# Will this change to a Trainium2 kernel pass its check?

The kernel runs 3 model parts in a row (unet, mamba780, pythia1b) on the 8 cores of one Trainium2 chip. It is written with Tile and Bass and kept as a source tree under src/, which a build step joins into one file. The check builds it, runs it in the instruction-level simulator with the race detector on, and compares the outputs with a reference. The source before the change passes.

## The change

~~~diff
--- a/src/pythia/prep.py
+++ b/src/pythia/prep.py
@@ -1,5 +1,6 @@
 from src.common.kernel import ACT, ALU, BF
 from src.common.stream import RING, TURN, ring
+from src.common.warm import warm
 from src.pythia.config import CHUNKS, COS, NROWS, ROT, ROWS, SCALE, SIN, TOK
 from src.pythia.plan import L_KP
 NVEC = len(ROWS) + 4
@@ -26,7 +27,7 @@
     v.wait_ge(dv, 3)
     v.scalar_tensor_tensor(rot[:, 0:32], eye[0:64, 32:64], sin[0:64], rot[:, 0:32], ALU.mult, ALU.add).then_inc(dv, 1)
     v.scalar_tensor_tensor(rot[:, 32:64], eye[0:64, 0:32], sin[0:64], rot[:, 32:64], ALU.mult, ALU.add).then_inc(dv, 1)
-def keys(k, banks):
+def keys(k, banks, spare):
     s, pe, a, kp, ka = k.sb, k.pe, k.act, k.sem("pk.pe"), k.sem("pk.ac")
     pe.wait_ge(ring(k, L_KP), TURN * (L_KP // RING + 1))
     for g in range(6):
@@ -36,6 +37,7 @@
         for i in range(8):
             mm = pe.transpose(bank[:, 128 * i : 128 * i + 128], s["kp"][:, b0 + i, 128 * m : 128 * m + 128], s["eye_bf"][:])
         mm.then_inc(kp, 1)
+        warm(k, 3, spare)
         a.wait_ge(kp, g + 1)
         a.activation(s["kT"][:, m, b0 : b0 + 8].rearrange("p b s -> p (b s)"), bank, ACT.Copy, scale=SCALE).then_inc(ka, 1)
 def gains(k):
--- a/src/schedule.py
+++ b/src/schedule.py
@@ -19,14 +19,14 @@
     load.late_dmas(k)
     k.act.wait_ge(arrival(k, 0, "B"), 16)
     prep.dmas(k)
-    warm(k, 12, k.ps[7])
+    warm(k, 22, k.ps[7])
     conv.convolve1(k)
     after_gather(k, 0)
     stream.issue(k, unet.L_C2 + 1, weights[unet.L_C2 + 1 : unet.L_K])
     conv.block2(k)
     after_gather(k, 1)
     stream.issue(k, unet.L_K, weights[unet.L_K :])
-    warm(k, 12, k.ps[0])
+    warm(k, 20, k.ps[0])
     conv.convolve2(k)
     conv.block3(k)
     p_prep.dmas(k)
@@ -36,7 +36,7 @@
     stream.issue(k, pythia.L_KP, pythia.early(k))
     prep.columns(k, k.ps[7])
     prep.diagonals(k)
-    warm(k, 14, k.ps[5])
+    warm(k, 18, k.ps[5])
     attention.run(k)
     conv.send(k, 3, "gB", 256)
     prep.gains(k)
@@ -45,7 +45,7 @@
     warm(k, 14, k.ps[5])
     output.project(k)
     p_prep.columns(k, k.ps[5])
-    p_prep.keys(k, (k.ps[0], k.ps[1]))
+    p_prep.keys(k, (k.ps[0], k.ps[1]), k.ps[7])
 def mamba_stream(k, y0):
     after_gather(k, 4)
     output.own_rows(k, y0)
@@ -121,7 +121,6 @@
         gate.turn(k, c, out)
     rows.squares_send(k)
     p_prep.gains(k)
-    warm(k, 5, k.ps[7])
 def pythia_layer(k, y1):
     b = k.ps
     load_table(k, SQRT)
--- a/src/unet/attention.py
+++ b/src/unet/attention.py
@@ -106,8 +106,7 @@
     v.tensor_tensor(s[h][:], mixed, s[rec][:], ALU.mult).then_inc(k.sem("un.h"), 1)
 def run(k):
     load_table(k, EXP_LN)
-    qkv.query(k)
-    qkv.key(k)
+    qkv.query_key(k)
     qkv.shared_query(k)
     qkv.evacuate(k)
     score(k, 0)
--- a/src/unet/qkv.py
+++ b/src/unet/qkv.py
@@ -6,24 +6,24 @@
 CUT = 256
 def loaded(k, i):
     k.pe.wait_ge(ring(k, i), TURN * (i // RING + 1))
-def query(k):
-    pe, w, g, bank = k.pe, k.sb["wq"], k.sb["gA"], k.ps[0]
-    def part(chunks, a, b, first, last):
+def query_key(k):
+    pe, g = k.pe, k.sb["gA"]
+    def part(bank, name, chunks, a, b, first, last):
         for ch in chunks:
-            mm = pe.matmul(bank[:, a:b], w[:, ch, 0:128], g[:, ch, COL + a : COL + b], start=(first and ch == 0), stop=(last and ch == 7), skip_group_check=True)
+            mm = pe.matmul(k.ps[bank][:, a:b], k.sb[name][:, ch, 0:128], g[:, ch, COL + a : COL + b], start=(first and ch == 0), stop=(last and ch == 7),
+                           skip_group_check=True)
         return mm
     loaded(k, L_Q)
+    loaded(k, L_K)
     pe.wait_ge(arrival(k, 2, "A"), 32)
-    part(range(8), 0, CUT, True, False)
+    part(0, "wq", range(8), 0, CUT, True, False)
+    part(1, "wk", range(8), 0, CUT, True, False)
     pe.wait_ge(arrival(k, 2, "F"), 64)
-    part((8, 9), 0, 512, False, False)
+    part(0, "wq", (8, 9), 0, 512, False, False)
+    part(1, "wk", (8, 9), 0, 512, False, False)
     pe.wait_ge(arrival(k, 2, "B"), 32)
-    part(range(8), CUT, 512, False, True).then_inc(k.sem("un.q1"), 1)
-def key(k):
-    loaded(k, L_K)
-    for ch in range(CHUNKS):
-        mm = k.pe.matmul(k.ps[1][:], k.sb["wk"][:, ch, 0:128], k.sb["gA"][:, ch, COL : COL + 512], start=(ch == 0), stop=(ch == 9))
-    mm.then_inc(k.sem("un.k1"), 1)
+    part(0, "wq", range(8), CUT, 512, False, True).then_inc(k.sem("un.q1"), 1)
+    part(1, "wk", range(8), CUT, 512, False, True).then_inc(k.sem("un.k1"), 1)
 def shared_query(k):
     loaded(k, L_QS)
     for ch in range(CHUNKS):
~~~

## Review

The diff merges query and key in src/unet/qkv.py, so banks k.ps[0] and k.ps[1] now fill in interleaved parts. This look reads the file before the change: which waits and semaphores govern the two banks, who evacuates them, and what do the later functions write?

~~~text
$ cat -n src/unet/qkv.py | sed -n '1,75p'
1	from src.common.exchange import arrival
2	from src.common.kernel import ACT, ALU
3	from src.common.stream import RING, TURN, ring
4	from src.unet.config import CHUNKS, COL
5	from src.unet.plan import L_K, L_KS, L_Q, L_QS, L_V, L_VS
6	CUT = 256
7	def loaded(k, i):
8	    k.pe.wait_ge(ring(k, i), TURN * (i // RING + 1))
9	def query(k):
10	    pe, w, g, bank = k.pe, k.sb["wq"], k.sb["gA"], k.ps[0]
11	    def part(chunks, a, b, first, last):
12	        for ch in chunks:
13	            mm = pe.matmul(bank[:, a:b], w[:, ch, 0:128], g[:, ch, COL + a : COL + b], start=(first and ch == 0), stop=(last and ch == 7), skip_group_check=True)
14	        return mm
15	    loaded(k, L_Q)
16	    pe.wait_ge(arrival(k, 2, "A"), 32)
17	    part(range(8), 0, CUT, True, False)
18	    pe.wait_ge(arrival(k, 2, "F"), 64)
19	    part((8, 9), 0, 512, False, False)
20	    pe.wait_ge(arrival(k, 2, "B"), 32)
21	    part(range(8), CUT, 512, False, True).then_inc(k.sem("un.q1"), 1)
22	def key(k):
23	    loaded(k, L_K)
24	    for ch in range(CHUNKS):
25	        mm = k.pe.matmul(k.ps[1][:], k.sb["wk"][:, ch, 0:128], k.sb["gA"][:, ch, COL : COL + 512], start=(ch == 0), stop=(ch == 9))
26	    mm.then_inc(k.sem("un.k1"), 1)
27	def shared_query(k):
28	    loaded(k, L_QS)
29	    for ch in range(CHUNKS):
30	        for half in range(2):
31	            at = COL + 256 * half
32	            mm = k.pe.matmul(k.ps[3][64 * half : 64 * half + 64, 0:256], k.sb["wq"][:, ch, 128:192], k.sb["gA"][:, ch, at : at + 256],
33	                             start=(ch == 0), stop=(ch == 9), tile_position=(0, 64 * half))
34	    mm.then_inc(k.sem("un.q2"), 1)
35	def shared_key(k):
36	    loaded(k, L_KS)
37	    for ch in range(CHUNKS):
38	        for half in (0, 64):
39	            mm = k.pe.matmul(k.ps[2][half : half + 64, :], k.sb["wk"][:, ch, 128:192], k.sb["gA"][:, ch, COL : COL + 512],
40	                             start=(ch == 0), stop=(ch == 9), tile_position=(0, half))
41	    mm.then_inc(k.sem("un.k2"), 1)
42	def value(k, blocks):
43	    loaded(k, L_V)
44	    loaded(k, L_VS)
45	    for t in blocks:
46	        out = k.ps[4 + t // 3][:, 160 * (t % 3) : 160 * (t % 3) + 160]
47	        for ch in range(CHUNKS):
48	            mm = k.pe.matmul(out, k.sb["gA"][:, ch, COL + 128 * t : COL + 128 * t + 128], k.sb["wv"][:, ch, :], start=(ch == 0), stop=(ch == 9))
49	        if t >= 2:
50	            mm.then_inc(k.sem("un.v"), 1)
51	def evacuate(k):
52	    s, a, v, qa, qd = k.sb, k.act, k.dve, k.sem("un.qa"), k.sem("un.qd")
53	    a.wait_ge(k.sem("in.dv"), 9)
54	    a.wait_ge(k.sem("un.q1"), 1)
55	    a.activation(s["q0"][:], k.ps[0][:], ACT.Identity, bias=s["bcol"][:, 0:1], scale=0.125).then_inc(qa, 1)
56	    a.wait_ge(k.sem("un.k2"), 1)
57	    a.activation(s["ks"][:], k.ps[2][:], ACT.Identity, bias=s["bcol"][:, 3:4]).then_inc(qa, 1)
58	    v.wait_ge(k.sem("un.k1"), 1)
59	    v.tensor_scalar(s["k0"][:], k.ps[1][:], s["bcol"][:, 2:3], None, ALU.add).then_inc(qd, 1)
60	    v.wait_ge(k.sem("un.q2"), 1)
61	    v.tensor_scalar(s["qs"][:], k.ps[3][:, 0:256], 0.125, s["bcol"][:, 1:2], ALU.mult, ALU.add).then_inc(qd, 1)
62	def evacuate_value(k):
63	    s, v = k.sb, k.dve
64	    v.wait_ge(k.sem("un.v"), 1)
65	    bias = s["bvb"][:].unsqueeze(1).to_broadcast([128, 3, 160])
66	    v.tensor_tensor(s["v0"][:, 0:3], k.ps[4][:, 0:480].rearrange("p (t c) -> p t c", t=3), bias, ALU.add)
67	    v.wait_ge(k.sem("un.v"), 2)
68	    v.tensor_tensor(s["v0"][:, 3], k.ps[5][:, 0:160], s["bvb"][:], ALU.add).then_inc(k.sem("un.qd"), 1)
~~~

The file showed that query waits on arrival(k, 2) "A", "F" and "B", and that evacuate reads k.ps[0] to k.ps[3] after un.q1, un.k2, un.k1 and un.q2. The diff also changes the warm calls of src/schedule.py: what stands before and after each of them, and which banks are named around them?

~~~text
$ cat -n src/schedule.py | sed -n '1,80p'
1	from src.common import arena, stream
2	from src.common.exchange import GAIN, PIECES, arrival, on_rank0_wait, sends_done
3	from src.common.kernel import BF
4	from src.common.warm import warm
5	from src.common.tables import EXP, GELU, SILU, SQRT, load_table
6	from src.mamba import conv as m_conv, decay, gate, norm, output as m_output, plan as mamba, prep, proj, rows, ssd
7	from src.pythia import attention as p_attention, ffn, norm as p_norm, output as p_output, plan as pythia, prep as p_prep, qkv as p_qkv
8	from src.unet import attention, conv, load, output, plan as unet
9	def after_gather(k, n):
10	    k.sp.wait_ge(arrival(k, n, "B"), 16 * (n // 2 + 1))
11	def unet_layer(k):
12	    load.dmas(k)
13	    weights = unet.loads(k)
14	    stream.issue(k, 0, weights[0 : unet.L_C2 + 1])
15	    load.turn(k)
16	    prep.columns_begin(k)
17	    prep.masks(k)
18	    conv.block1(k)
19	    load.late_dmas(k)
20	    k.act.wait_ge(arrival(k, 0, "B"), 16)
21	    prep.dmas(k)
22	    warm(k, 12, k.ps[7])
23	    conv.convolve1(k)
24	    after_gather(k, 0)
25	    stream.issue(k, unet.L_C2 + 1, weights[unet.L_C2 + 1 : unet.L_K])
26	    conv.block2(k)
27	    after_gather(k, 1)
28	    stream.issue(k, unet.L_K, weights[unet.L_K :])
29	    warm(k, 12, k.ps[0])
30	    conv.convolve2(k)
31	    conv.block3(k)
32	    p_prep.dmas(k)
33	    after_gather(k, 2)
34	    stream.issue(k, mamba.L_Z, mamba.loads(k))
35	    stream.issue(k, mamba.L_O, mamba.output_loads(k))
36	    stream.issue(k, pythia.L_KP, pythia.early(k))
37	    prep.columns(k, k.ps[7])
38	    prep.diagonals(k)
39	    warm(k, 14, k.ps[5])
40	    attention.run(k)
41	    conv.send(k, 3, "gB", 256)
42	    prep.gains(k)
43	    prep.repeats(k)
44	    k.pe.wait_ge(k.sem("un.h"), 8)
45	    warm(k, 14, k.ps[5])
46	    output.project(k)
47	    p_prep.columns(k, k.ps[5])
48	    p_prep.keys(k, (k.ps[0], k.ps[1]))
49	def mamba_stream(k, y0):
50	    after_gather(k, 4)
51	    output.own_rows(k, y0)
52	    stream.issue(k, pythia.L_K, pythia.resident(k, "kqvp"))
53	    stream.issue(k, pythia.L_UP0, pythia.up(k, 0))
54	    stream.issue(k, pythia.L_UP1, pythia.up(k, 1))
55	def mamba_layer(k, y0):
56	    b = k.ps
57	    k.pe.wait_ge(k.sem("pk.ac"), 6)
58	    output.turn_rows(k)
59	    norm.squares(k)
60	    proj.begin(k)
61	    proj.dt(k, b[0])
62	    norm.sums(k, b[7])
63	    proj.channels(k, b[3], 384)
64	    proj.channels(k, b[1], 768)
65	    decay.steps(k, b[0])
66	    decay.cumulate(k, b[0])
67	    decay.fades(k, 0, b[7])
68	    proj.channels(k, b[2], 896)
69	    decay.fades(k, 1, b[0])
70	    norm.spread(k, b[6])
71	    m_conv.pad(k)
72	    for x in (2, 0, 1):
73	        m_conv.scale(k, x)
74	    proj.channels(k, b[4], 512)
75	    decay.fades(k, 2, b[7])
76	    proj.channels(k, b[5], 640)
77	    decay.fades(k, 3, b[0])
78	    for x in (3, 4):
79	        m_conv.scale(k, x)
80	    m_conv.taps(k, 0)
~~~

In lines 1 to 80 the warm calls stand at lines 22, 29, 39 and 45, on k.ps[7], k.ps[0] and k.ps[5], with prep.columns on k.ps[7] at line 37. Banks 0, 5 and 7 may thus carry tiles at those moments. Which functions name k.ps[0], k.ps[1], k.ps[5], k.ps[7], or the banks aliased as b[7], over the whole of src/?

~~~text
$ grep -rnE 'ps\[[0157]\]|b\[7\]|warm\(|k\.ps\b *$|ps\[[^0-9]' src
src/mamba/ssd.py:23:    b4, b5, eye = k.ps[4][:].bitcast(BF), k.ps[5][:].bitcast(BF), s["eye_bf"]
src/mamba/ssd.py:36:    b4, b5 = k.ps[4][:].bitcast(BF), k.ps[5][:].bitcast(BF)
src/schedule.py:22:    warm(k, 12, k.ps[7])
src/schedule.py:29:    warm(k, 12, k.ps[0])
src/schedule.py:37:    prep.columns(k, k.ps[7])
src/schedule.py:39:    warm(k, 14, k.ps[5])
src/schedule.py:45:    warm(k, 14, k.ps[5])
src/schedule.py:47:    p_prep.columns(k, k.ps[5])
src/schedule.py:48:    p_prep.keys(k, (k.ps[0], k.ps[1]))
src/schedule.py:56:    b = k.ps
src/schedule.py:62:    norm.sums(k, b[7])
src/schedule.py:67:    decay.fades(k, 0, b[7])
src/schedule.py:75:    decay.fades(k, 2, b[7])
src/schedule.py:81:    decay.fades(k, 4, b[7])
src/schedule.py:94:    ssd.link(k, b[7])
src/schedule.py:104:    ssd.states(k, b[7], b[0])
src/schedule.py:108:    ssd.carried(k, 2, b[7])
src/schedule.py:115:    m_output.partial24(k, b[7])
src/schedule.py:124:    warm(k, 5, k.ps[7])
src/schedule.py:126:    b = k.ps
src/schedule.py:131:    m_output.sum24(k, b[6], b[7])
src/schedule.py:132:    p_norm.mean(k, b[7])
src/schedule.py:133:    p_norm.variance(k, b[7])
src/schedule.py:138:    p_qkv.project(k, 0, b[7])
src/schedule.py:141:    p_qkv.finish(k, (b[7], b[0], b[1]), b[2])
src/schedule.py:147:    p_attention.mix(k, b[7])
src/schedule.py:163:    p_output.rows(k, b[7])
src/common/warm.py:1:def warm(k, n, bank):
src/common/arena.py:25:        k.ps[i] = k.nc.alloc_psum_tensor(f"bank{i}", [P, 512], F32)
src/common/arena.py:31:        tiles = [t[:] for t in (*(k.sb[n] for n in sorted(k.sb.touched)), *(k.ps[i] for i in sorted(k.ps.touched)), *dram)]
src/unet/output.py:33:    bank, eye = k.ps[0][:].bitcast(BF), s["eye_bf"]
src/unet/conv.py:47:    wide, fold = k.ps[0][:].bitcast(BF)[:, 0:512], k.ps[1][:].bitcast(BF)[:, 0:128]
src/unet/conv.py:59:    convolve(k, 0, k.sb["wc1"], L_C1, k.sb["gA"], k.ps[4], k.ps[5], load.vectors)
src/unet/conv.py:62:    wide, fold = k.ps[4][:], k.ps[5][:, 0:128]
src/unet/attention.py:9:    lo, hi = (k.ps[b] for b in RING[t % 2])
src/unet/attention.py:28:        v.tensor_reduce(k.sb["negm"][:, head, col : col + 1], k.ps[bank][:], AXIS.X, ALU.max, negate=True).then_inc(k.sem("un.mx"), 1)
src/unet/attention.py:55:        mm = scores_t(k, k.ps[b], slice(0, 512), 64 * i, s["k0"][:, r], s["q0"][:], s["mrow"][:])
src/unet/attention.py:62:        a.activation(s["pt"][:, i, rt], k.ps[b][:], ACT.Exp).then_inc(ex, 1)
src/unet/attention.py:69:            bank, cols = k.ps[TURNED[pair][half]], slice(256 * rt, 256 * rt + 256)
src/unet/attention.py:74:        src = k.ps[TURNED[pair][half]][:].rearrange("p (r t) -> p r t", r=2)
(51 lines in all)
~~~

The lines of src/schedule.py place attention.run at line 40 after the warm call on k.ps[5] at line 39; the merged projection runs inside it. This look reads the caller named in the diff: in what order do the banks get read?

~~~text
$ cat -n src/unet/attention.py | sed -n '66,130p'
66	    for rt in range(2):
67	        for half in range(2):
68	            r = slice(256 * pair + 128 * rt, 256 * pair + 128 * rt + 128)
69	            bank, cols = k.ps[TURNED[pair][half]], slice(256 * rt, 256 * rt + 256)
70	            mm = scores_t(k, bank, cols, 64 * half, s["ks"][:, r], s["qs"][:], s["mrowc"][:])
71	    mm.then_inc(k.sem("un.st"), 1)
72	    a.wait_ge(k.sem("un.st"), 7 + pair)
73	    for half in range(2):
74	        src = k.ps[TURNED[pair][half]][:].rearrange("p (r t) -> p r t", r=2)
75	        a.activation(s["ptc"][:, 2 * pair : 2 * pair + 2, 256 * half : 256 * half + 256], src, ACT.Exp).then_inc(ex, 1)
76	def mix_own(k, rt):
77	    k.pe.wait_ge(k.sem("un.ex"), 2 * rt + 3 if rt < 3 else 10)
78	    if rt == 0:
79	        k.pe.wait_ge(k.sem("un.mx"), 12)
80	    for bank in (0, 1):
81	        for head in range(2):
82	            val = k.sb["ones_bf"][:, 0:64] if bank else k.sb["v0"][:, rt, 64 * head : 64 * head + 64]
83	            mm = k.pe.matmul(k.ps[bank][64 * head : 64 * head + 64, :], val, k.sb["pt"][:, head, rt], start=(rt == 0), stop=(rt == 3),
84	                             tile_position=(0, 64 * head))
85	    if rt == 3:
86	        mm.then_inc(k.sem("un.st"), 1)
87	def mix_shared(k):
88	    k.pe.wait_ge(k.sem("un.ex"), 14)
89	    for rt in range(4):
90	        for bank, val in ((6, k.sb["v0"][:, rt, 128:160]), (7, k.sb["ones_bf"][:, 0:32])):
91	            for j in range(4):
92	                mm = k.pe.matmul(k.ps[bank][32 * j : 32 * j + 32, 0:128], val, k.sb["ptc"][:, rt, 128 * j : 128 * j + 128],
93	                                 start=(rt == 0), stop=(rt == 3), tile_position=(0, 32 * j))
94	    mm.then_inc(k.sem("un.st"), 1)
95	def normalize(k, i):
96	    a, v, s = k.act, k.dve, k.sb
97	    rec, mixed, sums, h = (("rec0", k.ps[0][:], k.ps[1][:], "h0"), ("rec1", k.ps[6][:, 0:128], k.ps[7][:, 0:128], "h1"))[i]
98	    ln = k.sem("un.ln")
99	    a.wait_ge(k.sem("un.st"), 9 + i)
100	    a.activation(s[rec][:], sums, ACT.Ln).then_inc(ln, 1)
101	    a.wait_ge(ln, 1 + i)
102	    a.activation(s[rec][:], s[rec][:], ACT.Exp, scale=-1.0).then_inc(k.sem("un.nm"), 1)
103	    v.wait_ge(k.sem("un.nm"), 1 + i)
104	    if i == 0:
105	        v.wait_ge(k.sem("agl"), PIECES * 3)
106	    v.tensor_tensor(s[h][:], mixed, s[rec][:], ALU.mult).then_inc(k.sem("un.h"), 1)
107	def run(k):
108	    load_table(k, EXP_LN)
109	    qkv.query(k)
110	    qkv.key(k)
111	    qkv.shared_query(k)
112	    qkv.evacuate(k)
113	    score(k, 0)
114	    score(k, 1)
115	    qkv.shared_key(k)
116	    score(k, 2)
117	    qkv.value(k, (0, 1))
118	    score(k, 3)
119	    qkv.value(k, (2, 3))
120	    for t in range(4):
121	        maximum(k, t)
122	    qkv.evacuate_value(k)
123	    score(k, 4)
124	    minus_max(k, k.ps[0], ((0, 0, range(4)), (64, 1, range(4))), 8)
125	    k.act.wait_ge(k.sem("un.st"), 1)
126	    k.act.copy(k.sb["mrow"][:], k.ps[0][:]).then_inc(k.sem("un.ex"), 1)
127	    own(k, 0)
128	    own(k, 1)
129	    score(k, 5)
130	    maximum(k, 4)
~~~

attention.py showed that evacuate precedes score(k, 0), and that mix_shared writes k.ps[7] and normalize reads it before un.h. One hazard of the diff: the added warm calls in keys overwrite k.ps[7]. Which banks does output.project write, who evacuates them, and do the functions there wait for each other?

~~~text
$ cat -n src/unet/output.py | sed -n '1,60p'
1	from src.common.exchange import arrival, gather160, to_rank0
2	from src.common.kernel import ALU, BF
3	from src.common.stream import RING, TURN, ring
4	from src.unet.config import BO, CHUNKS, COL, MINE
5	from src.unet.plan import L_O
6	def project(k):
7	    pe, v, s, o, y, g, vec = k.pe, k.dve, k.sb, k.sem("un.o"), k.sem("un.y"), k.sb["gB"], k.sb["vec"]
8	    def part(chunks, a, b, first, last):
9	        for ch in chunks:
10	            mm = pe.matmul(k.ps[2][:, a:b], s["wo"][:, ch, 0:128], g[:, ch, COL + a : COL + b], start=(first and ch == 0), stop=(last and ch == 7), skip_group_check=True)
11	        return mm
12	    pe.wait_ge(ring(k, L_O), TURN * (L_O // RING + 1))
13	    pe.wait_ge(arrival(k, 3, "A"), 32)
14	    part(range(8), 0, 256, True, False)
15	    pe.wait_ge(arrival(k, 3, "F"), 64)
16	    part((8, 9), 0, 512, False, False)
17	    pe.wait_ge(arrival(k, 3, "B"), 32)
18	    part(range(8), 256, 512, False, True).then_inc(o, 1)
19	    for ch in range(CHUNKS):
20	        for j in range(4):
21	            at = COL + 128 * j
22	            mm = pe.matmul(k.ps[3][32 * j : 32 * j + 32, 0:128], s["wo"][:, ch, 128:160], g[:, ch, at : at + 128],
23	                           start=(ch == 0), stop=(ch == 9), tile_position=(0, 32 * j))
24	    mm.then_inc(o, 1)
25	    v.wait_ge(o, 1)
26	    v.scalar_tensor_tensor(s["x0"][:], k.ps[2][:], vec[:, BO, 0:1], s["xn0"][:], ALU.add, ALU.add).then_inc(y, 1)
27	    v.wait_ge(o, 2)
28	    v.scalar_tensor_tensor(s["x1"][:], k.ps[3][:, 0:128], vec[:, BO, 1:2], s["xn1"][:], ALU.add, ALU.add).then_inc(y, 1)
29	    k.pool.wait_ge(y, 2)
30	    gather160(k, 4, s["yT"], 0, s["x0"][:, 0:384], s["x1"], 256)
31	def turn_rows(k):
32	    pe, v, s, o, y = k.pe, k.dve, k.sb, k.sem("un.o"), k.sem("un.y")
33	    bank, eye = k.ps[0][:].bitcast(BF), s["eye_bf"]
34	    pe.wait_ge(y, 2)
35	    for i in range(4):
36	        pe.transpose(bank[:, 128 * i : 128 * i + 128], s["x0"][:, 128 * i : 128 * i + 128], eye[:])
37	    pe.transpose(bank[:, 512:640], s["x1"][:], eye[:]).then_inc(o, 1)
38	    v.wait_ge(o, 3)
39	    v.tensor_copy(s["xt"][:, :, 0:128], bank[:, 0:512].rearrange("p (i c) -> p i c", i=4)).then_inc(y, 1)
40	    v.tensor_copy(s["xt"][:, :, 128:160], bank[:, 512:640].rearrange("p (j c) -> p j c", j=4)).then_inc(y, 1)
41	def rows_view(dram):
42	    return dram.rearrange("(i p) c -> p i c", p=128)
43	def own_rows(k, dram):
44	    k.sp.wait_ge(k.sem("un.y"), 4)
45	    k.sp.dma_start(out=rows_view(dram)[:, :, 0:MINE], in_=k.sb["xt"][:]).then_inc(k.sem("un.own"), 16)
46	def send_rows(k, dram):
47	    k.pool.wait_ge(k.sem("un.y"), 4)
48	    to_rank0(k, lambda r: [(rows_view(dram)[:, :, MINE * r : MINE * r + MINE], k.sb["xt"][:])], "un.rows")
~~~

The bank list ended at the 40-line limit in src/unet/attention.py, so the 11 lines after that point are missing. The semaphores in and around the touched code include un.q1, un.k1, un.k2, un.h, pk.pe and pk.ac; the lines of warm itself are open too. Where are un.h and pk.ac waited for, and does warm carry an increment?

~~~text
$ grep -rnE 'un\.(q1|k1|k2|q2|h|qd|qa)"|pk\.(pe|ac)"|def warm|pe\.matmul\(bank|def arrival|def ring' src
src/mamba/proj.py:13:            mm = pe.matmul(bank[:, 6 * i : 6 * i + 6], s["yT"][:, ch, 128 * i : 128 * i + 128], s["win"][:, ch, DT:DT_END], start=(ch == 0), stop=(ch == 9))
src/mamba/proj.py:17:        mm = k.pe.matmul(bank[:, 0:384], k.sb["win"][:, ch, first : first + 128], k.sb["yT"][:, ch], start=(ch == 0), stop=(ch == 9))
src/mamba/proj.py:22:        mm = k.pe.matmul(bank[:, 0:384], k.sb["yT"][:, ch, 128 * i : 128 * i + 128], k.sb["win"][:, ch, Z : Z + MINE], start=(ch == 0), stop=(ch == 9))
src/mamba/norm.py:21:            mm = pe.matmul(bank[:, i : i + 1], s["sq"][:, ch, 128 * i : 128 * i + 128], s["wcol"][:, ch : ch + 1], start=(ch == 0), stop=(ch == 9))
src/mamba/norm.py:31:        mm = pe.matmul(bank[:, 128 * i : 128 * i + 128], s["rst"][:, i : i + 1].to_broadcast([128, 128]), s["eye"][:])
src/mamba/output.py:39:            mm = pe.matmul(bank[32 * n : 32 * n + 32, :], s["gT24"][:, m], s["wor"][:, m, 512 * n : 512 * n + 512], start=(m == 0), stop=(m == 2),
src/mamba/output.py:59:            mm = pe.matmul(bank[:, LAST * ch : LAST * ch + LAST], s["r24"][:, h, 128 * ch : 128 * ch + 128], s["pick"][0:96, 32 + 24 * h : 56 + 24 * h],
src/mamba/output.py:67:    pe.matmul(bank_s[:, 0:LAST], s["ones_f"][0:LAST, :], s["dgs"][:]).then_inc(k.sem("mo.pe24"), 1)
src/mamba/decay.py:31:    pe.matmul(bank[:, 0:18], s["tri"][:], s["da"][:])
src/mamba/decay.py:32:    pe.matmul(bank[:, 18:36], s["ones_f"][:], s["da"][:]).then_inc(k.sem("md.pe"), 1)
src/mamba/decay.py:49:    pe.matmul(bank[:, 0 : 128 * n], s["eye_bf"][:], s["mask4"][:, 0 : 128 * n], start=True, stop=False)
src/mamba/decay.py:53:            mm = pe.matmul(bank[:, 128 * i : 128 * i + 128], s[term][:, q : q + 1].to_broadcast([128, 128]), s["tri_bf"][:], start=False,
src/mamba/rows.py:21:        mm = pe.matmul(bank[:], s["gT"][:, m, 128 * i : 128 * i + 128], s["wor"][:, m, 512 * n : 512 * n + 512], start=(m == 0), stop=(m == 2))
src/mamba/rows.py:47:                mm = pe.matmul(banks[i][32 * n : 32 * n + 32, :], lhs, src[:, i, 512 * n : 512 * n + 512], start=(src is s["rb"]), stop=(src is s["rx"]),
src/mamba/ssd.py:12:        mm = pe.matmul(bank[:, t], s["putT"][:, t], s["getT"][:, t])
src/mamba/ssd.py:53:        pe.matmul(bank[:, 0:MINE], s["put2"][:, c], s["vald2"][:, c]).then_inc(sp, 1)
src/mamba/ssd.py:64:        pe.matmul(bank[:, 128 * m : 128 * m + 128], s["valT"][:, m, 128 * c : 128 * c + 128], s["dskip"][:, m], start=(m == 0), stop=False, skip_group_check=True)
src/mamba/ssd.py:66:        mm = pe.matmul(bank[:, HEAD * h : HEAD * h + HEAD], s["E"][:, 6 * c + h], s["vald"][:, c, HEAD * h : HEAD * h + HEAD],
src/mamba/ssd.py:71:    k.pe.matmul(bank[:, 0:MINE], k.sb["getT"][:, 128 * c : 128 * c + 128], k.sb["S2" if c == 2 else "S1"][:]).then_inc(k.sem("ms.pe"), 1)
src/mamba/prep.py:32:    pe.matmul(bank[:, 64:82], s["ones_bf"][0:1, :], s["brow3"][:]).then_inc(tp, 1)
src/pythia/output.py:13:    pe.matmul(bank[:, 0 : TOK * CHUNKS], s["eye8"][:], s["xT"][:].rearrange("p c t -> p (c t)"), start=True, stop=False, skip_group_check=True)
src/pythia/output.py:18:            pe.matmul(bank[:, TOK * o : TOK * o + TOK], s["pwo"][:, m, 128 * o : 128 * o + 128], s["mixT"][:, m], start=False, stop=False, skip_group_check=True)
src/pythia/output.py:24:            mm = pe.matmul(bank[:, TOK * o : TOK * o + TOK], s["wdown"][:, j, 128 * o : 128 * o + 128], s["hid"][:, j], start=False,
src/pythia/attention.py:10:    pe.wait_ge(k.sem("pk.ac"), 6)
src/pythia/attention.py:13:            mm = pe.matmul(bank_t[:, b : b + 1], s["kT"][:, m, b], qk[:, 0, m, b : b + 1], start=(b + m == 0), stop=(b == TOK - 1 and m == 1), skip_group_check=True)
src/pythia/attention.py:19:        pe.matmul(bank[0:TOK, PAST : PAST + 1], s["prod"][:, m], s["ones_f"][:, 0:1], start=(m == 0), stop=(m == 1))
src/pythia/attention.py:41:    pe.matmul(bank_d[:, 0 : 2 * TOK], s["ones_f"][0:TOK, :], s["dg2"][:].rearrange("p i t -> p (i t)")).then_inc(ap, 1)
src/pythia/attention.py:53:            mm = pe.matmul(bank[:, TOK * m + b : TOK * m + b + 1], s["vp"][:, b, 128 * m : 128 * m + 128], s["pT"][:, b : b + 1],
src/pythia/ffn.py:12:            mm = pe.matmul(bank[:, TOK * j : TOK * j + TOK], s["wup"][:, ch, 128 * j : 128 * j + 128], s["hm"][:, ch], start=(ch == 0), stop=(ch == 15))
src/pythia/qkv.py:13:            mm = pe.matmul(bank[:, TOK * m : TOK * m + TOK], s[w][:, ch, 128 * m : 128 * m + 128], s["ha"][:, ch], start=(ch == 0), stop=(ch == 15))
src/pythia/qkv.py:25:    pe.matmul(bank_r[0 : 2 * ROT, 0 : 2 * TOK], s["rot"][:], qk[0 : 2 * ROT, :, 0, :]).then_inc(qp, 1)
src/pythia/prep.py:30:    s, pe, a, kp, ka = k.sb, k.pe, k.act, k.sem("pk.pe"), k.sem("pk.ac")
src/schedule.py:44:    k.pe.wait_ge(k.sem("un.h"), 8)
src/schedule.py:57:    k.pe.wait_ge(k.sem("pk.ac"), 6)
src/common/warm.py:1:def warm(k, n, bank):
src/common/warm.py:3:        k.pe.matmul(bank[:], k.sb["eye_bf"][:], k.sb["warm"][:])
src/common/stream.py:3:def ring(k, i):
src/common/exchange.py:4:def arrival(k, n, piece):
src/common/groupnorm.py:27:            mm = k.pe.matmul(bank[:, 2 * b : 2 * b + 2], block, term[:, 2 * a : 2 * a + 2], start=(a + b == 0 and term is hi),
src/unet/conv.py:35:    s, a, h = k.sb, k.act, k.sem("un.h")
(64 lines in all)
~~~

project fills k.ps[2] and k.ps[3], no k.ps[7] in output.py lines 1 to 60. Hazard two: k.ps[1] is now written after arrival "A" alone, where key came after "F" and "B"; conv.py line 47 names a view of k.ps[1] as fold. Which banks do block2 and block3 hold, who reads them, how does un.h advance?

~~~text
$ cat -n src/unet/conv.py | sed -n '8,84p'
8	def convolve(k, c, w, first, g, wide, fold, between=None):
9	    pe, cv = k.pe, k.sem("un.cv")
10	    def taps(chunks, a, b, begin, end):
11	        for j in range(3):
12	            i = first + j
13	            pe.wait_ge(ring(k, i), TURN * (i // RING + 1))
14	            for ch in chunks:
15	                at = COL - 1 + j
16	                mm = pe.matmul(wide[:, a:b], w[:, ch, j, 0:128], g[:, ch, at + a : at + b], start=(begin and j + ch == 0),
17	                               stop=(end and j == 2 and ch == 7), skip_group_check=True)
18	        return mm
19	    pe.wait_ge(arrival(k, c, "A"), 16)
20	    taps(range(8), 0, 256, True, False)
21	    pe.wait_ge(arrival(k, c, "F"), 32)
22	    taps((8, 9), 0, 512, False, False)
23	    pe.wait_ge(arrival(k, c, "B"), 16)
24	    taps(range(8), 256, 512, False, True).then_inc(cv, 1)
25	    if between:
26	        between(k)
27	    for j in range(3):
28	        for ch in range(CHUNKS):
29	            for q in range(4):
30	                at = COL - 1 + j + 128 * q
31	                mm = pe.matmul(fold[32 * q : 32 * q + 32, 0:128], w[:, ch, j, 128:160], g[:, ch, at : at + 128],
32	                               start=(j + ch == 0), stop=(j * CHUNKS + ch == 29), tile_position=(0, 32 * q))
33	    mm.then_inc(cv, 1)
34	def activate(k, n, src0, src1, func):
35	    s, a, h = k.sb, k.act, k.sem("un.h")
36	    if n:
37	        a.wait_ge(k.sem("agl"), PIECES * n)
38	    a.wait_ge(k.sem("gn.dv"), DVE_STEPS * n + 18)
39	    a.activation(s["h0"][:], src0, func, bias=s["gn_bi"][:, 0:1], scale=s["gn_sc"][:, 0:1]).then_inc(h, 1)
40	    a.wait_ge(k.sem("gn.dv"), DVE_STEPS * n + 19)
41	    a.activation(s["h1"][:], src1, func, bias=s["gn_bi"][:, 1:2], scale=s["gn_sc"][:, 1:2]).then_inc(h, 1)
42	def send(k, n, buf, cut):
43	    k.pool.wait_ge(k.sem("un.h"), 2 * n + 2)
44	    gather160(k, n, k.sb[buf], COL, k.sb["h0"][:], k.sb["h1"], cut)
45	def block1(k):
46	    s, vec, v, a = k.sb, k.sb["vec"], k.dve, k.act
47	    wide, fold = k.ps[0][:].bitcast(BF)[:, 0:512], k.ps[1][:].bitcast(BF)[:, 0:128]
48	    v.wait_ge(k.sem("in.pe"), 1)
49	    k.pe.wait_ge(k.sem("in.grp"), 1)
50	    moments_both(k, 0, wide, fold)
51	    load.first_vectors(k)
52	    combine(k, 0, vec[:, G1], vec[:, B1], vec[:, ZERO])
53	    a.wait_ge(k.sem("gn.dv"), 2)
54	    a.copy(s["x0"][:], wide)
55	    a.copy(s["x1"][:], fold)
56	    activate(k, 0, wide, fold, ACT.Silu)
57	    send(k, 0, "gA", CUT)
58	def convolve1(k):
59	    convolve(k, 0, k.sb["wc1"], L_C1, k.sb["gA"], k.ps[4], k.ps[5], load.vectors)
60	def block2(k):
61	    vec, v, cv = k.sb["vec"], k.dve, k.sem("un.cv")
62	    wide, fold = k.ps[4][:], k.ps[5][:, 0:128]
63	    v.wait_ge(k.sem("in.dv"), 9)
64	    for a, src in enumerate((wide, fold)):
65	        v.wait_ge(cv, 1 + a)
66	        moments(k, 1, a, src, vec[:, S1])
67	    combine(k, 1, vec[:, G2], vec[:, B2], vec[:, S1])
68	    activate(k, 1, wide, fold, ACT.Silu)
69	    send(k, 1, "gB", CUT)
70	def convolve2(k):
71	    convolve(k, 1, k.sb["wc2"], L_C2, k.sb["gB"], k.ps[2], k.ps[3])
72	def block3(k):
73	    s, vec, v, cv, dv = k.sb, k.sb["vec"], k.dve, k.sem("un.cv"), k.sem("un.res")
74	    v.wait_ge(k.sem("un.h"), 2)
75	    for a, (out, bank, x) in enumerate((("xn0", k.ps[2][:], "x0"), ("xn1", k.ps[3][:, 0:128], "x1"))):
76	        v.wait_ge(cv, 3 + a)
77	        v.scalar_tensor_tensor(s[out][:], bank, vec[:, S2, a : a + 1], s[x][:], ALU.add, ALU.add).then_inc(dv, 1)
78	        v.wait_ge(dv, 1 + a)
79	        moments(k, 2, a, s[out][:], vec[:, ZERO])
80	    combine(k, 2, vec[:, GA], vec[:, BA], vec[:, ZERO])
81	    activate(k, 2, s["xn0"][:], s["xn1"][:], ACT.Identity)
82	    send(k, 2, "gA", 256)
~~~

conv.py showed block1 on k.ps[0] and k.ps[1], block3 on k.ps[2] and k.ps[3], and un.h at 6 after three blocks. Hazard three: the wait for L_K now stands ahead of the query, so its load must not need the query. How are the loads numbered, as qkv.py imports them?

~~~text
$ cat -n src/unet/plan.py | sed -n '1,60p'
1	from concourse import bass
2	from src.common.kernel import BF, F32, P
3	from src.unet.config import CHUNKS, MINE, PITCH
4	PLAN = [
5	    ("eye", (P, 128), F32, "CONST", 0),
6	    ("groups", (P, 512), BF, "CONST", 512),
7	    ("groups_f", (P, 512), F32, "UA", 14944),
8	    ("eye_bf", (P, 128), BF, "CONST", 2560),
9	    ("ones_bf", (P, 128), BF, "CONST", 2816),
10	    ("wc1", (P, CHUNKS, 3, MINE), BF, "UW", 0),
11	    ("wc2", (P, CHUNKS, 3, MINE), BF, "UW", 9600),
12	    ("wq", (P, CHUNKS, 192), BF, "UW", 19200),
13	    ("wk", (P, CHUNKS, 192), BF, "UW", 23040),
14	    ("wv", (P, CHUNKS, MINE), BF, "UW", 26880),
15	    ("wo", (P, CHUNKS, MINE), BF, "UW", 30080),
16	    ("gA", (P, CHUNKS, PITCH), BF, "UG", 0),
17	    ("gB", (P, CHUNKS, PITCH), BF, "UG", 11520),
18	    ("xt", (P, 4, MINE), BF, "UA", 0),
19	    ("x0", (P, 512), BF, "UA", 1280),
20	    ("x1", (P, 128), BF, "UA", 2304),
21	    ("xn0", (P, 512), F32, "UA", 2560),
22	    ("xn1", (P, 128), F32, "UA", 4608),
23	    ("h0", (P, 512), BF, "UA", 5120),
24	    ("h1", (P, 128), BF, "UA", 6144),
25	    ("vrow", (16, MINE), BF, "UA", 6400),
26	    ("vrow4", (16, 128), BF, "UA", 6720),
27	    ("vec", (P, 11, 2), F32, "UA", 6976),
28	    ("gn_st", (P, 12), F32, "UA", 7072),
29	    ("gn_mv", (P, 4), F32, "UA", 7136),
30	    ("gn_gm", (P, 4), F32, "UA", 7168),
31	    ("gn_hi", (P, 4), BF, "CONST", 1536),
32	    ("gn_lo", (P, 4), BF, "CONST", 1568),
33	    ("gn_ms", (P, 2), F32, "CONST", 1600),
34	    ("gn_sc", (P, 2), F32, "UA", 7200),
35	    ("gn_bi", (P, 2), F32, "UA", 7232),
36	    ("brow", (4, 128), BF, "UA", 7264),
37	    ("brv", (1, MINE), BF, "UA", 7520),
38	    ("bcol", (P, 4), F32, "UA", 7840),
39	    ("bvb", (P, MINE), F32, "UA", 7872),
40	    ("q0", (P, 512), BF, "UA", 8512),
41	    ("k0", (P, 512), BF, "UA", 9536),
42	    ("qs", (P, 256), BF, "UA", 10560),
43	    ("ks", (P, 512), BF, "UA", 11072),
44	    ("v0", (P, 4, MINE), BF, "UA", 12096),
45	    ("negm", (P, 3, 4), BF, "UA", 13376),
46	    ("mrow", (P, 512), BF, "UA", 13408),
47	    ("mrowc", (P, 256), BF, "UA", 14432),
48	    ("rec0", (P, 512), F32, "UA", 14944),
49	    ("rec1", (P, 128), F32, "UA", 16992),
50	    ("inv64", (P, 128), BF, "CONST", 3072),
51	    ("warm", (P, 512), BF, "MA", 26496),
52	    ("neghalf", (P, 128), F32, "CONST", 3456),
53	    ("pt", (P, 2, 4, 512), BF, "UG", 0),
54	    ("ptc", (P, 4, 512), BF, "MA", 12288),
55	    ("yT", (P, CHUNKS, 384), BF, "YT", 0),
56	]
57	L_C1, L_C2, L_Q, L_QS, L_K, L_KS, L_V, L_VS, L_O = 0, 3, 6, 7, 8, 9, 10, 11, 12
58	LOADS = 13
59	def _rows(dst, src):
60	    by = src.rearrange("(r q) n -> r q n", q=160)
~~~

Line 3 of src/common/stream.py defines ring, and qkv.py line 8 waits on ring(k, i) for TURN * (i // RING + 1). Hazard three also needs the sender's side: which engine issues each load, does issue wait before reusing a ring place, and can two loads meet the same count?

~~~text
$ cat -n src/common/stream.py | sed -n '1,40p'
1	RING = 8
2	TURN = 48
3	def ring(k, i):
4	    return k.sem(f"w{i % RING}")
5	def issue(k, first, loads):
6	    for i, parts in enumerate(loads, first):
7	        assert len(parts) == 3
8	        if i >= RING:
9	            k.sp.wait_ge(ring(k, i), TURN * (i // RING))
10	        for dst, src in parts:
11	            k.sp.dma_start(out=dst, in_=src).then_inc(ring(k, i), 16)
~~~

Hazard four concerns what the added warm calls read: src/common/warm.py multiplies "eye_bf" by "warm" into the bank, and src/common/arena.py allocates the banks at line 25. Where do tiles get their offsets?

~~~text
$ cat -n src/common/arena.py | sed -n '1,60p'
1	from contextlib import contextmanager
2	from src.common.kernel import BF, F32, P
3	BASE, END = 16512, 229344
4	SIZES = dict(CONST=8192, UW=33280, UG=23040, UA=19968, MO=9216, PK=49152, MA=27648, MW=29568, YT=7680, SPARE=4960)
5	START, _at = {}, BASE
6	for _name, _size in SIZES.items():
7	    START[_name] = _at
8	    _at += _size
9	assert _at <= END, _at
10	def pack(region, byte, tensors):
11	    rows = []
12	    for name, shape, dtype in tensors:
13	        size = 2 if dtype == BF else 4
14	        for n in shape[1:]:
15	            size *= n
16	        rows.append((name, shape, dtype, region, byte))
17	        byte += (size + 31) // 32 * 32
18	    assert byte <= SIZES[region], (region, name, byte)
19	    return rows
20	def place(k, plan):
21	    for name, shape, dtype, region, byte in plan:
22	        k.sb[name] = k.nc.alloc_sbuf_tensor_at(name, list(shape), dtype, offset=START[region] + byte)
23	def banks(k):
24	    for i in range(8):
25	        k.ps[i] = k.nc.alloc_psum_tensor(f"bank{i}", [P, 512], F32)
26	@contextmanager
27	def section(k, name, dram=(), engines=("pe", "act", "dve", "pool", "sp")):
28	    k.sb.touched, k.ps.touched, done = frozenset(), frozenset(), {}
29	    with k.tc.tile_critical(name=name, done=done):
30	        yield
31	        tiles = [t[:] for t in (*(k.sb[n] for n in sorted(k.sb.touched)), *(k.ps[i] for i in sorted(k.ps.touched)), *dram)]
32	        for e in engines:
33	            fin = k.sem(f"{name}.{e}")
34	            getattr(k, e).nop().then_inc(fin, 1)
35	            done[(fin, 1)] = tiles
~~~

stream.py guards load 8, L_K, by ring 0 at 48 on SP alone, with no wait on the query; plan.py puts wk at UW 23040, past wq. arena.py left open who shares MA 26496, where "warm" takes 1024 bytes. Who else lies in MA there, who writes "warm", and does keys wait on ka before refilling a bank?

~~~text
$ grep -rnE '"MA"|\["warm"\]|wait_ge\(k[ap], |bank = .*banks\[|for _ in range\(n\)' src
src/mamba/plan.py:15:PLAN += pack("MA", 7680, [("rb", (P, 3, CH), BF)])
src/mamba/plan.py:21:PLAN += pack("MA", 0, [("sq", (P, CHUNKS, 384), BF)])
src/mamba/plan.py:22:PLAN += pack("MA", 0, [("sz", (P, 3, MINE), BF), ("mg", (P, 3, MINE), BF), ("gT", (P, 3, 384), BF), ("sqj", (P, MINE), BF)])
src/mamba/plan.py:23:PLAN += pack("MA", 7680, [("Rb", (P, 384), F32), ("uS", (P, 5, 392), BF), ("valT", (P, 3, 384), BF), ("putT", (P, 384), BF), ("getT", (P, 384), BF)])
src/mamba/plan.py:24:PLAN += pack("MA", 16992, [
src/pythia/plan.py:7:PLAN += pack("MA", 0, [("kp", (P, TOK, HEAD), BF)])
src/pythia/plan.py:18:PLAN += pack("MA", 0, [("rv", (P, 8, 2 * TOK), F32), ("po", (P, CHUNKS, TOK), F32), ("ysl", (P, 2, TOK), F32),
src/pythia/prep.py:33:        m, b0, bank = g // 3, 8 * (g % 3), banks[g % 2][:].bitcast(BF)
src/pythia/prep.py:35:            pe.wait_ge(ka, g - 1)
src/pythia/prep.py:39:        a.wait_ge(kp, g + 1)
src/common/warm.py:2:    for _ in range(n):
src/common/warm.py:3:        k.pe.matmul(bank[:], k.sb["eye_bf"][:], k.sb["warm"][:])
src/unet/plan.py:51:    ("warm", (P, 512), BF, "MA", 26496),
src/unet/plan.py:54:    ("ptc", (P, 4, 512), BF, "MA", 12288),
src/unet/load.py:43:    v.memset(s["warm"][:], 0.0)
~~~

prep.py line 35 waits on ka at g - 1 before a bank is refilled; load.py line 43 writes "warm". Still open is src/mamba/plan.py line 24, a list packed from MA 16992. Does it reach MA 26496, where the added warm calls read? How start treats a whole bank remains unread as well.

~~~text
$ cat -n src/mamba/plan.py | sed -n '1,50p'
1	from concourse import bass
2	from src.common.arena import pack
3	from src.common.kernel import BF, F32, P
4	from src.mamba.config import BC, CH, CHUNKS, DT, EXTRA, LAST, MINE, ROWS, U, WIDTH, Z
5	from src.unet.plan import LOADS as UNET_LOADS
6	KC = CHUNKS + EXTRA
7	PLAN = pack("CONST", 4096, [("tri", (P, 128), F32), ("ones_f", (P, 128), F32), ("mask4", (P, 512), BF), ("mask_f", (P, 512), F32)])
8	PLAN += pack("MW", 0, [("win", (P, KC, WIDTH), BF)])
9	PLAN += pack("CONST", 1632, [("tri_bf", (P, 128), BF), ("dah", (P, 18), BF), ("dal", (P, 18), BF), ("gT24", (P, 3, 32), BF)])
10	PLAN += pack("MO", 0, [("wor", (P, 3, CH), BF)])
11	PLAN += pack("UG", 0, [("rx", (ROWS, 3, CH), BF), ("r24", (96, 2, CH), BF), ("link", (P, 384), BF), ("put2", (P, 2, 128), BF), ("pb", (P, 2, CH), BF),
12	                       ("ssg24", (LAST, 8), F32), ("ssg", (P, 8, 3), F32)])
13	PLAN += pack("UG", 9216, [("yb", (P, 3, 512), BF)])
14	PLAN += pack("UG", 15360, [("p24", (96, 512), BF)])
15	PLAN += pack("MA", 7680, [("rb", (P, 3, CH), BF)])
16	PLAN += pack("UA", 6400, [
17	    ("E", (P, 18, 128), BF), ("vald", (P, 3, MINE), BF), ("vald2", (P, 2, MINE), BF), ("S1", (P, MINE), BF), ("S2", (P, MINE), BF),
18	    ("ysum", (P, 2, MINE), F32)])
19	PLAN += pack("UA", 19456, [("wcol", (P, 10), BF), ("pick", (P, 80), BF)])
20	PLAN += pack("UA", 2560, [("xrow", (LAST, CH), BF), ("xres", (P, 12, LAST), BF)])
21	PLAN += pack("MA", 0, [("sq", (P, CHUNKS, 384), BF)])
22	PLAN += pack("MA", 0, [("sz", (P, 3, MINE), BF), ("mg", (P, 3, MINE), BF), ("gT", (P, 3, 384), BF), ("sqj", (P, MINE), BF)])
23	PLAN += pack("MA", 7680, [("Rb", (P, 384), F32), ("uS", (P, 5, 392), BF), ("valT", (P, 3, 384), BF), ("putT", (P, 384), BF), ("getT", (P, 384), BF)])
24	PLAN += pack("MA", 16992, [
25	    ("dg", (P, 20, 128), BF), ("dskip", (P, 3, 128), BF), ("mvrow", (17, 128), BF), ("trow", (4, 640), BF), ("brow3", (1, 18), BF),
26	    ("gcol", (P, 17), F32), ("tapc", (P, 20), F32), ("b18", (P, 18), F32), ("skc", (P, 3), F32), ("rst", (P, 3), F32),
27	    ("dx", (P, 18), F32), ("dl", (P, 18), F32), ("dt", (P, 18), F32), ("da", (P, 18), F32), ("na", (P, 6), F32), ("nrl", (P, 18), F32),
28	    ("tot", (P, 18), F32), ("er", (P, 18), F32), ("de", (P, 18), F32), ("et", (P, 18), F32), ("ssq", (P, 3), F32),
29	    ("rs", (P, 3), F32), ("rs24", (24, 1), F32), ("pickx", (P, 80), F32)])
30	PLAN += pack("UG", 12288, [("pb2", (P, CH), BF)])
31	FIRST = UNET_LOADS
32	L_Z, L_ZX, L_U, L_UX, L_BC, L_BCX, L_DT, L_DTX, L_O = range(FIRST, FIRST + 9)
33	LOADS = FIRST + 9
34	def _rows(dst, src):
35	    by = src.rearrange("(r q) n -> r q n", q=160)
36	    return [(dst[:, 0:8], src.rearrange("(r q) n -> q r n", q=160)[0:128])] + [(dst[:, 8 + h], by[:, 128 + h : 160 : 2]) for h in range(2)]
37	def _extra(dst, src):
38	    last = src[1408:1440].rearrange("(c h) n -> c h n", h=2)
39	    return [(dst[:, 10], src[1280:1408]), (dst[0:96, 11], src[1440:1536]), (dst[0:16, 12:14], last)]
40	def loads(k):
41	    win, w = k.sb["win"], {x: k.ins[f"mamba780_w_{x}"] for x in ("z", "u", "dt")}
42	    mine = w["u"][:, bass.ds(k.rank(k.sp) * MINE, MINE)]
43	    out = []
44	    for at, n, src in ((Z, MINE, w["z"]), (U, MINE, mine), (BC, 256, w["u"][:, 3072:3328]), (DT, 6, w["dt"])):
45	        out += [_rows(win[:, :, at : at + n], src[0:1280]), _extra(win[:, :, at : at + n], src)]
46	    return out
47	def output_loads(k):
48	    by = k.ins["mamba780_w_o"].rearrange("(m p) n -> p m n", p=128)
49	    return [[(k.sb["wor"][:, m], by[:, m]) for m in range(3)]]
50	def vectors(k):
~~~

The list at src/mamba/plan.py line 24 ends below "warm": 16992 + 5120 + 768 + 256 + 1280 + 64 + 2 x 96 + 96 + 2 x 32 + 4 x 96 + 32 + 5 x 96 + 3 x 32 + 320 = 26,144 for dg to pickx, the last row; that is under 26496. Does the changed kernel pass the check?

## Verdict

1. The change interleaves the query (k.ps[0]) and key (k.ps[1]) by gather pieces, alters warm counts, adds one warm call of three matmuls per group in keys on k.ps[7], and drops the warm call of five at src/schedule.py line 124.
2. gA reads: wk keeps the split of wq: chunks 0 to 7 of columns 0:256 after "A", chunks 8 and 9 after "F", columns 256:512 after "B". Each part follows its wait; the key came after all three.
3. k.ps[1] early: block1 reads it on ACT before un.h and send (conv.py 53-57); convolve1 waits on that gather. block3 uses banks 2 and 3.
4. L_K wait earlier: SP issues load 8 after gather 1, guarded by ring 0 at 48 (stream.py 8-9); nothing there needs the query. wk (UW 23040) follows wq (UW 19200).
5. k.ps[7]: normalize reads it before un.h; three blocks add 6, normalize 2, and PE waits for 8 at schedule.py line 44. project uses banks 2 and 3. The later norm.sums is behind keys on PE.
6. "warm" at MA 26496: the list from MA 16992 ends at 26144. The extents of kp and rb rest on constants not read; overlap is unlikely.
7. Weightiest, still open: columns 256:512 of k.ps[1] begin with start=False, so start must mark the whole bank. The rule was not read. project relies on it in k.ps[2]; it likely holds.

Forecast: passes.

## The check

~~~text
tile_stack_unet_mamba780_pythia1b.py: 36 modules, 1795 lines
Relative error of output 0 in the simulator: 2.764e-03
Relative error of output 1 in the simulator: 4.701e-03
Relative error of output 2 in the simulator: 5.452e-03
1 passed
~~~

## What the pass rests on

The changed kernel passes, with errors from 2.764e-03 to 5.452e-03. The third key part of the changed src/unet/qkv.py stands behind arrival "B". How does src/common/exchange.py fill gA, and which semaphore marks "B"?

~~~text
$ cat -n src/common/exchange.py | sed -n '1,60p'
1	from concourse.replica_groups import get_cc_xor_peer_info
2	from src.common.kernel import CORES
3	PIECES = 64
4	def arrival(k, n, piece):
5	    return k.sem(f"ag{n % 2}{piece}")
6	def gather160(k, n, buf, col, wide, fold, cut):
7	    width = wide.shape[1]
8	    js = width // 128
9	    send = k.pool.remote_dma_broadcast_einops
10	    def straight(piece, a, b):
11	        send(buf[:, 0:8, col + a : col + b], wide[:, a:b], repeat="R p t -> S p R t", remote_sem=arrival(k, n, piece), local_sem=k.sem("agl"))
12	    straight("A", 0, cut)
13	    for h in range(2):
14	        src = fold[h : 32 * js : 2, :]
15	        send(buf[:, 8 + h, col : col + width], src, repeat="R (j c) t -> S (R c) (j t)", sizes={"j": js},
16	             remote_sem=arrival(k, n, "F"), local_sem=k.sem("agl"))
17	    straight("B", cut, width)
18	def engines(rank):
19	    return get_cc_xor_peer_info(rank, rank).peer_dma_mask.bit_count()
20	GAIN = sum(engines(r) for r in range(1, CORES))
21	def to_rank0(k, moves, sem):
22	    for arm in k.pool.switch_core_id(n=128):
23	        r = arm.logical % CORES
24	        if r == 0:
25	            k.pool.nop()
26	            continue
27	        peer = get_cc_xor_peer_info(arm.logical, r)
28	        assert peer.peer_dma_mask.bit_count() == engines(r)
29	        for dst, src in moves(r):
30	            k.pool.remote_dma(dst, src, k.sem(sem), k.sem("p2p"), peer.peer_pid, peer.peer_routing_id, peer.peer_dma_mask)
31	def on_rank0_wait(k, sem, value):
32	    for arm in k.pool.switch_core_id(n=128):
33	        if arm.logical % CORES == 0:
34	            k.pool.wait_ge(k.sem(sem), value)
35	        else:
36	            k.pool.nop()
37	def sends_done(k, transfers):
38	    for arm in k.pool.switch_core_id(n=128):
39	        r = arm.logical % CORES
40	        if r:
41	            k.pool.wait_ge(k.sem("p2p"), transfers * engines(r))
42	        else:
43	            k.pool.nop()
~~~

Piece "B" is a broadcast into chunks 0 to 7, columns from cut on, and it adds to the semaphore named by gather parity and piece. The key part for columns CUT to 512 reads that range. Does the detector order a remote broadcast with its reader by the arrival semaphore, and what do the pages say of the start rule?

~~~text
$ grep -rnE 'RaceCondition|race detector|start=False|pending.zero|zero region|remote_dma_broadcast' docs
(library or docs, not printed)
~~~

Do any lines of the library under lib/concourse tie RaceCondition to a remote broadcast, or describe what start does to the rest of a PSUM bank?

~~~text
$ grep -rnE 'class RaceCondition|RaceCondition\(|pending.zero|zero.region|def remote_dma_broadcast' lib/concourse
(library or docs, not printed)
~~~

docs/trainium-docs/memories/02-psum.md, lines 111 and 124 to 129, says that on TRN2 a matmul with start=True resets the has_written bits, though not the data, across the full bank of its output in those 32-partition quadrants that it writes. The first key matmul writes all 128 partitions of bank 1, so the first start=False matmul on columns 256:512 there replaces what they held; that open hazard closes. Whether the detector orders a remote broadcast with its reader, those lines did not show. Does the key part fail when it alone precedes the wait on arrival "B"?

The wait on arrival(k, 2, "B") at 32 in query_key stands ahead of the last key part, which reads chunks 0 to 7 of gA from column CUT to 512. The broadcast of src/common/exchange.py line 17 writes those bytes on every peer. With the part moved above the wait, PE reads them while piece B may still be landing, and nothing before it on PE covers piece B of gather 2. The query keeps its own wait. The kernel should fail with a data race between the broadcast and the matmul.

~~~diff
--- a/src/unet/qkv.py
+++ b/src/unet/qkv.py
@@ -21,9 +21,9 @@
     pe.wait_ge(arrival(k, 2, "F"), 64)
     part(0, "wq", (8, 9), 0, 512, False, False)
     part(1, "wk", (8, 9), 0, 512, False, False)
+    part(1, "wk", range(8), CUT, 512, False, True).then_inc(k.sem("un.k1"), 1)
     pe.wait_ge(arrival(k, 2, "B"), 32)
     part(0, "wq", range(8), CUT, 512, False, True).then_inc(k.sem("un.q1"), 1)
-    part(1, "wk", range(8), CUT, 512, False, True).then_inc(k.sem("un.k1"), 1)
 def shared_query(k):
     loaded(k, L_QS)
     for ch in range(CHUNKS):
~~~

The build should succeed and the run should stop with a RaceCondition between a remote broadcast into gA and a PE matmul that reads gA in query_key.

~~~text
tile_stack_unet_mamba780_pythia1b.py: 36 modules, 1795 lines
E   concourse.bass_interp.WorkerRaceCondition: Worker process crashed during simulation: 1 (exit code 1), 2 (exit code 1), 4 (exit code 1), 5 (exit code 1), 7 (exit code 1), 8 (exit code 1)
E   Worker 1 raised bass_rust.RaceCondition: Multi-core race on timed_kernel/gA_105: prior op issued by core 0, current op issued by core 0 (detected on core 0)
E   READ(timed_kernel/gA_105) without proper synchronization with prior op WRITE(timed_kernel/gA_105) that updates ag0B to 18, but this READ only waited on ag0B >= 16.
E   Prior Instruction I-983 :  PL RemoteDMABroadcastHostgenTriggerAnt out=[dt.bfloat16@timed_kernel/gA_105_set+288:[[5760, 128], [576, 8], [1, 256]]] in=[dt.bfloat16@timed_kernel/h0_112_set+256:[[512, 128], [1, 256]]] contiguous_bytes=512 remote_sem=120 remote_sem_name=ag0B local_sem_update=SyncUpdate(sync_type='semaphore', id=118, ant_name='agl', update_mode='sem-add-imm', update_value=16, update_reg=None) src_stride_d=0 src_stride_i=262144 src_stride_j=0 dst_stride_s=1152 dst_stride_i=262144 dst_stride_j=0 dim_i=128 dim_j=1 dst_shared=False cce=0 cce_dtype=0 replica_group_size=8 port_peer_only=False  layer=timed_kernel
E   Current Instruction I-1130 :  PE Matmult out=[dt.float32@bank1_set+256:[[512, 128], [1, 256]]] in=[dt.bfloat16@timed_kernel/gA_105_set+288:[[5760, 128], [1, 256]], dt.bfloat16@timed_kernel/wk_102_set:[[1920, 128], [1, 128]]] start_tensor_calc=False stop_tensor_calc=False tile_size=(128, 128) tile_position=(0, 0)  layer=timed_kernel
E   Prior WRITE AP: PhysicalAccessPattern(ap=[[5760, 128], [1, 256]], offset=288, dtype=dt.bfloat16, dynamic_ap_info=None, memref='timed_kernel/gA_105', memsetref='timed_kernel/gA_105_set', shape_register=None, bass_ap=None)
E   Current READ AP: PhysicalAccessPattern(ap=[[5760, 128], [1, 256]], offset=288, dtype=dt.bfloat16, dynamic_ap_info=None, memref='timed_kernel/gA_105', memsetref='timed_kernel/gA_105_set', shape_register=None, bass_ap=None)
E   Shadow view of prior WRITE:250
E   Shadow view of current READ:250
E   Prior Instruction Traceback:
E     File "test_sim_stack_unet_mamba780_pythia1b.py", line 1161, in test_tile_stack_unet_mamba780_pythia1b
E       _rtest()
E     File "test_sim_stack_unet_mamba780_pythia1b.py", line 867, in test_tile_stack_unet_mamba780_pythia1b
E       _ret = tile_stack_unet_mamba780_pythia1b_kernel(tc, ins, outs)
E     File "src/main.py:9, in tile_stack_unet_mamba780_pythia1b_kernel
E       schedule__run(common_kernel__Kernel(tc, ins, outs))
E     File "src/schedule.py:183, in schedule__run
E       schedule__unet_layer(k)
E     File "src/schedule.py:31, in schedule__unet_layer
E       unet_conv__block3(k)
E     File "src/unet/conv.py:82, in unet_conv__block3
E       unet_conv__send(k, 2, "gA", 256)
E     File "src/unet/conv.py:44, in unet_conv__send
E       common_exchange__gather160(k, n, k.sb[buf], unet_config__COL, k.sb["h0"][:], k.sb["h1"], cut)
E     File "src/common/exchange.py:17, in common_exchange__gather160
E       straight("B", cut, width)
E     File "src/common/exchange.py:11, in straight
E       send(buf[:, 0:8, col + a : col + b], wide[:, a:b], repeat="R p t -> S p R t", remote_sem=common_exchange__arrival(k, n, piece), local_sem=k.sem("agl"))
E     File "concourse/bass.py", line 830, in remote_dma_broadcast_einops
E   Current Instruction Traceback:
E     File "test_sim_stack_unet_mamba780_pythia1b.py", line 1161, in test_tile_stack_unet_mamba780_pythia1b
E       _rtest()
E     File "test_sim_stack_unet_mamba780_pythia1b.py", line 867, in test_tile_stack_unet_mamba780_pythia1b
E       _ret = tile_stack_unet_mamba780_pythia1b_kernel(tc, ins, outs)
E     File "src/main.py:9, in tile_stack_unet_mamba780_pythia1b_kernel
E       schedule__run(common_kernel__Kernel(tc, ins, outs))
E     File "src/schedule.py:183, in schedule__run
E       schedule__unet_layer(k)
E     File "src/schedule.py:40, in schedule__unet_layer
...
E     File "src/unet/qkv.py:13, in part
E       mm = pe.matmul(k.ps[bank][:, a:b], k.sb[name][:, ch, 0:128], g[:, ch, unet_config__COL + a : unet_config__COL + b], start=(first and ch == 0), stop=(last and ch == 7),
E   caused by RuntimeError: in instruction I-1130: OpDebugInfo(OpDebugInfoData { op_name: None, tensorizer_id: None, filename: Some("tile_stack_unet_mamba780_pythia1b.py"), lineno: Some(1109), bass_funcname: Some("unet_qkv__query_key.<locals>.part"), kernel_name: Some("test_tile_stack_unet_mamba780_pythia1b:timed_kernel"), 
E   (The other workers' errors are in this exception's `raised`, and on stderr.)
1 failed
~~~

## Why

In the changed src/unet/qkv.py, query_key waits on PE for "A" at 32, "F" at 64 and "B" at 32 ahead of the wq and wk matmuls that read each piece of gA, and the check passed. With the last wk part alone moved above the "B" wait, the run stopped with a RaceCondition: the broadcast from src/common/exchange.py line 17 updates ag0B to 18, while the matmul into bank 1 had waited only for 16. The runs do not isolate the "A" and "F" waits, the earlier L_K wait, the start flags in bank 1 or the warm calls.

In the source before the change and in the version that passed, PE waited for ag0B at 32 before the query and key matmuls on piece B of gA; the run that moved one key part ahead of that wait failed.

Read before the verdict: src/unet/qkv.py:1-75, src/schedule.py:1-80, src/unet/attention.py:66-130, src/unet/output.py:1-60, src/unet/conv.py:8-84, src/unet/plan.py:1-60, src/common/stream.py:1-40, src/common/arena.py:1-60, src/mamba/plan.py:1-50.
